# Will this change to a Trainium2 kernel pass its check?

The kernel runs 3 model parts in a row (gemma, jetmoe, whisper) on the 8 cores of one Trainium2 chip. It is written with Tile and Bass and kept as a source tree under src/, which a build step joins into one file. The check builds it, runs it in the instruction-level simulator with the race detector on, and compares the outputs with a reference. The source before the change passes.

## The change

~~~diff
--- a/src/common/stream.py
+++ b/src/common/stream.py
@@ -9,23 +9,24 @@
         self.sems = [tc.alloc_semaphore(f"stream{n}") for n in range(SEMAPHORES)]
     def restart(self):
         self.cursor = 0
-    def room(self, name, shape, dtype, fill=False):
+    def room(self, name, shape, dtype):
         t = self._next(name, shape, dtype)
-        if fill:
-            self.nc.vector.memset(t[:], 0.0)
-        else:
-            self.nc.vector.memset(t[0:1, 0, 0:1], 0.0)
+        self.nc.vector.memset(t[0:1, 0, 0:1], 0.0)
         return t
-    def _next(self, name, shape, dtype):
+    def later(self, name, shape, dtype):
+        at = self._take(shape, dtype)
+        return lambda: self.arena.raw(name, shape, dtype, at)
+    def _take(self, shape, dtype):
         need = width(dtype)
         for n in shape[1:]:
             need *= n
         need = (need + 63) // 64 * 64
         if self.cursor + need > self.size:
             self.cursor = 0
-        t = self.arena.raw(name, shape, dtype, self.base + self.cursor)
         self.cursor += need
-        return t
+        return self.base + self.cursor - need
+    def _next(self, name, shape, dtype):
+        return self.arena.raw(name, shape, dtype, self._take(shape, dtype))
     def load(self, name, shape, dtype, *sources):
         t = self._next(name, shape, dtype)
         sem = self.sems[self.turn % len(self.sems)]
--- a/src/jetmoe/combine.py
+++ b/src/jetmoe/combine.py
@@ -1,12 +1,12 @@
+from src.common.kernel import ALU
 from src.common.order import mm
-from src.jetmoe.config import D, SHARED_TILES, SLOT_TILES
+from src.jetmoe.config import BOTH, D
 def tile(k, i, slots, y, hsT, sd, send):
     at = slice(i * 128, i * 128 + 128)
     for n in range(0, D, 512):
         ps = k.acc([128, 512])
-        pairs = [(hsT[m][0:w, at], sd[m][0:w, n : n + 512]) for m, (_, w) in enumerate(SHARED_TILES)]
-        pairs += [(slots.back[m][0:w, i, :], y[m][0:w, n : n + 512]) for m, (_, w) in enumerate(SLOT_TILES)]
-        k.matmuls(ps[:], pairs)
-        k.evac(send[:, n : n + 512], ps[:])
-        yield mm(4, 512)
+        cut = slice(n, n + 512)
+        k.matmuls(ps[:], [(hsT[0][:, at], sd[:, cut]), (slots.back[:, i, :], y[0][:, cut]), (hsT[1][0:BOTH, at], y[1][0:BOTH, cut])])
+        k.nc.vector.tensor_tensor(send[:, cut], ps[:], send[:, cut], ALU.add)
+        yield mm(3, 512)
 
--- a/src/jetmoe/config.py
+++ b/src/jetmoe/config.py
@@ -5,10 +5,12 @@
 INNER = 2816
 FT = INNER // 128
 SHARED = 176
-SHARED_TILES = ((0, 128), (128, SHARED - 128))
+TOKENS = 512
 CAP = 160
+REST = CAP - 128
+BOTH = REST + SHARED - 128
 BLOCK = 384
-SLOT_TILES = ((0, 128), (128, CAP - 128))
+SLOT_TILES = ((0, 128), (128, REST))
 EPS = 1e-5
 CUTS = [(PARTS, 0, 128), (PARTS - 16, 128, WIDTH)]
 ALL8 = ("core_a", "core_b", "hbm")
--- a/src/jetmoe/gates.py
+++ b/src/jetmoe/gates.py
@@ -1,6 +1,6 @@
-from src.common.arena import BF16, F32
+from src.common.arena import BF16, F32, I32
 from src.common.kernel import ALU
-from src.jetmoe.config import CAP, SLOT_TILES, TT
+from src.jetmoe.config import CAP, TOKENS, TT
 class Slots:
     def __init__(self, k):
         self.g = k.place("m_small", [128, TT], BF16)
@@ -8,33 +8,35 @@
     def make(self, k):
         nc, c, g = k.nc, k.consts, self.g
         small = lambda dtype, at: k.place("m_small", [128, TT], dtype, at=at)
-        m, one, scan, pos = (small(F32, 32 * n) for n in (1, 2, 3, 4))
+        m, one, scan, self.pos = (small(F32, 32 * n) for n in (1, 2, 3, 4))
         nc.vector.tensor_scalar(m[:], g[:], 0.0, None, ALU.not_equal)
         nc.vector.memset(one[:], 1.0)
         nc.vector.tensor_tensor_scan(scan[:], one[:], m[:], 0.0, ALU.mult, ALU.add)
-        own, before = small(BF16, 160), small(BF16, 192)
+        own, before, all_ = small(BF16, 160), small(BF16, 192), small(BF16, 224)
         nc.vector.tensor_copy(own[:], m[:])
         nc.vector.tensor_tensor(before[:], scan[:], m[:], ALU.subtract)
+        nc.vector.tensor_copy(all_[:], scan[:])
         tri = k.place("m_tri", [128, 2, 128], BF16)
         nc.vector.tensor_scalar(tri[:, 0, :], c.ramp[:, 0:128], c.row[:, 0:1], None, ALU.is_ge)
         nc.vector.memset(tri[:, 1, :], 1.0)
         ps = k.tr([128, 8], F32)
         nc.tensor.matmul(ps[:, 0:TT], tri[:, 0, :], own[:], start=True, stop=False)
         nc.tensor.matmul(ps[:, 0:TT], tri[:, 1, :], before[:], start=False, stop=True)
-        nc.vector.tensor_tensor(pos[:], ps[:, 0:TT], m[:], ALU.mult)
-        nc.vector.tensor_scalar_add(pos[:], pos[:], -1.0)
+        nc.tensor.matmul(ps[:, TT : TT + 1], tri[:, 1, :], all_[:, TT - 1 : TT], start=True, stop=True)
+        nc.vector.tensor_tensor(self.pos[:], ps[:, 0:TT], m[:], ALU.mult)
+        nc.vector.tensor_scalar_add(self.pos[:], self.pos[:], -1.0)
+        count = k.place("m_small", [128, 1], I32, at=256)
+        nc.vector.tensor_copy(count[:], ps[:, TT : TT + 1])
+        self.count = nc.values_load(count[0:1, 0:1], min_val=0, max_val=TOKENS)
         wide = [128, TT, CAP]
         self.pick = k.place("m_pick", wide, BF16)
         nc.vector.tensor_tensor(
-            self.pick[:], c.ramp[:, 0:CAP].unsqueeze(1).broadcast_to(wide), pos[:].unsqueeze(2).broadcast_to(wide), ALU.is_equal)
-        scaled = k.place("m_scaled", wide, BF16)
-        nc.vector.tensor_tensor(scaled[:], self.pick[:], g[:].unsqueeze(2).broadcast_to(wide), ALU.mult)
-        self.back = []
-        for n, (at, w) in enumerate(SLOT_TILES):
-            ps = k.tr([128, TT, 128])
-            for i in range(TT):
-                nc.tensor.transpose(ps[0:w, i, :], scaled[:, i, at : at + w], c.ident[:])
-            b = k.place(f"m_back{n}", [128, TT, 128], BF16)
-            k.evac(b[0:w], ps[0:w])
-            self.back.append(b)
+            self.pick[:], c.ramp[:, 0:CAP].unsqueeze(1).broadcast_to(wide), self.pos[:].unsqueeze(2).broadcast_to(wide), ALU.is_equal)
+        self.scaled = k.place("m_scaled", wide, BF16)
+        nc.vector.tensor_tensor(self.scaled[:], self.pick[:], g[:].unsqueeze(2).broadcast_to(wide), ALU.mult)
+        ps = k.tr([128, TT, 128])
+        for i in range(TT):
+            nc.tensor.transpose(ps[:, i, :], self.scaled[:, i, 0:128], c.ident[:])
+        self.back = k.place("m_back", [128, TT, 128], BF16)
+        k.evac(self.back[:], ps[:])
 
--- a/src/jetmoe/layer.py
+++ b/src/jetmoe/layer.py
@@ -2,15 +2,15 @@
 from src.common.arena import BF16
 from src.common.kernel import ALU
 from src.common.order import Event
-from src.jetmoe import combine, dispatch, experts, gates, shared
-from src.jetmoe.config import BLOCKS, CAP, CUTS, D, EPS, FT, KT, PARTS, SHARED_TILES, TT, WIDTH
+from src.jetmoe import combine, dispatch, experts, overflow, shared
+from src.jetmoe.config import BLOCKS, CAP, CUTS, D, EPS, FT, KT, PARTS, TT, WIDTH
 SCATTERED, GATHERED = 8000, 6000
 class JetMoe:
     def __init__(self, k, gemma):
         self.k, self.gemma = k, gemma
         self.h_all = k.place("m_h_all", [128, TT, 2304], BF16)
-        self.send = [k.place("send", [128, D], BF16, at=4608 * (i % 2)) for i in range(TT)]
-        self.recv = [k.place("recv", [128, D], BF16, at=4608 * i) for i in range(TT)]
+        self.send = [k.place("m_send", [128, D], BF16, at=4096 * i) for i in range(TT)]
+        self.recv = [k.place("m_recv", [128, D], BF16, at=4096 * i) for i in range(TT)]
         self.hsT = [k.place(f"m_hsT{m}", [128, 512], BF16) for m in range(2)]
         self.y1 = k.place("g_own", [PARTS, TT, WIDTH], BF16)
         self.ready = [Event() for _ in range(TT)]
@@ -23,8 +23,8 @@
         k = self.k
         self.w = shared.load(k)
         self.blocks, self.down = experts.load(k)
+        self.sd = shared.load_down(k)
         k.stream.restart()
-        self.sd = shared.load_down(k)
     def take_over(self, round2):
         k, g = self.k, self.gemma
         def stage(i, landed, recv):
@@ -47,7 +47,7 @@
             hT = yield from shared.turned(k, self.h_all, i, self.gain)
             if hs is not None:
                 yield from shared.back(k, hs, i - 1, self.hsT)
-            hs = yield from shared.product(k, hT, i, self.w)
+            hs = yield from shared.product(k, hT, i, self.w, self.slots)
         yield 0, 800
         yield from shared.back(k, hs, TT - 1, self.hsT)
         k.line.fire(self.shared, 0)
@@ -60,6 +60,10 @@
         yield self.ready[TT - 1]
         yield from dispatch.taken(k, self.h_all, self.slots, self.gain, hgT)
         yield self.shared
+        for send in self.send:
+            k.nc.gpsimd.memset(send[:], 0.0)
+        overflow.add(k, self.slots, self.h_all, self.gain, self.send)
+        shared.load_rest(k, y[1])
         yield from experts.hidden(k, hgT, self.blocks, hid)
         yield from experts.shrink(k, hid, self.down, yT, y)
         exchange = round3()
--- /dev/null
+++ b/src/jetmoe/overflow.py
@@ -0,0 +1,57 @@
+from src.common.arena import BF16, F32
+from src.common.kernel import ACT, ALU
+from src.jetmoe.config import CAP, D, FT, KT, TOKENS, TT
+PASS = 128
+PASSES = -(-(TOKENS - CAP) // PASS)
+def add(k, slots, h_all, gain, send):
+    with k.tc.If(slots.count > CAP):
+        pos = k.place("o_pos", [128, TT], F32)
+        k.nc.vector.tensor_scalar_add(pos[:], slots.pos[:], -float(CAP))
+        with k.tc.For_i(0, PASSES):
+            one_pass(k, slots, pos, h_all, gain, send)
+            k.nc.vector.tensor_scalar_add(pos[:], pos[:], -float(PASS))
+def one_pass(k, slots, pos, h_all, gain, send):
+    nc, c = k.nc, k.consts
+    wide = [128, TT, PASS]
+    pick, scaled, back = (k.place("o_pick", wide, BF16, at=1024 * n) for n in range(3))
+    nc.vector.tensor_tensor(
+        pick[:], c.ramp[:, 0:PASS].unsqueeze(1).broadcast_to(wide), pos[:].unsqueeze(2).broadcast_to(wide), ALU.is_equal)
+    nc.vector.tensor_tensor(scaled[:], pick[:], slots.g[:].unsqueeze(2).broadcast_to(wide), ALU.mult)
+    ps = k.tr([128, TT, 128])
+    for i in range(TT):
+        nc.tensor.transpose(ps[:, i, :], scaled[:, i, :], c.ident[:])
+    nc.vector.tensor_copy(back[:], ps[:])
+    hgT = k.place("o_hgT", [128, KT, PASS], BF16)
+    for kt in range(KT):
+        ps = k.fold([128, PASS])
+        k.matmuls(ps[:], ((h_all[:, i, kt * 128 : kt * 128 + 128], pick[:, i, :]) for i in range(TT)))
+        nc.vector.tensor_scalar(hgT[:, kt, :], ps[:], gain[:, kt : kt + 1], None, ALU.mult)
+    sums = [k.acc([128, 4, PASS]) for _ in range(4)]
+    for f in range(FT):
+        w = [k.place("o_w", [128, KT, 128], BF16, at=4096 * n) for n in range(2)]
+        for t, name in zip(w, ("gate", "up")):
+            src = k.ins[f"jetmoe_w_{name}"][0].rearrange("(k p) f -> p k f", p=128)
+            nc.sync.dma_start(out=t[:], in_=src[:, :, f * 128 : f * 128 + 128])
+        down = k.place("o_w", [128, D], BF16, at=8192)
+        nc.sync.dma_start(out=down[:], in_=k.ins["jetmoe_w_down"][0][f * 128 : f * 128 + 128, :])
+        ps = k.fold([128, 2, PASS])
+        for n, t in enumerate(w):
+            k.matmuls(ps[:, n, :], ((t[:, kt, :], hgT[:, kt, :]) for kt in range(KT)))
+        act, hid = k.place("o_act", [128, PASS], F32), k.place("o_hid", [128, PASS], BF16)
+        nc.scalar.activation(act[:], ps[:, 0, :], ACT.Silu)
+        nc.vector.tensor_tensor(hid[:], act[:], ps[:, 1, :], ALU.mult)
+        for n in range(KT):
+            nc.tensor.matmul(sums[n // 4][:, n % 4, :], down[:, n * 128 : n * 128 + 128], hid[:], start=f == 0, stop=f == FT - 1, skip_group_check=True)
+    yT, y = k.place("o_w", [128, KT, PASS], BF16), k.place("o_w", [128, D], BF16, at=4096)
+    for n in range(4):
+        nc.vector.tensor_copy(yT[:, 4 * n : 4 * n + 4, :], sums[n][:])
+        ps = k.tr([128, 4, 128])
+        for j in range(4):
+            nc.tensor.transpose(ps[:, j, :], yT[:, 4 * n + j, :], c.ident[:])
+        nc.vector.tensor_copy(y[:, n * 512 : n * 512 + 512], ps[:].rearrange("p j d -> p (j d)"))
+    for i in range(TT):
+        for n in range(0, D, 512):
+            ps = k.acc([128, 512])
+            k.matmuls(ps[:], [(back[:, i, :], y[:, n : n + 512])])
+            nc.vector.tensor_tensor(send[i][:, n : n + 512], ps[:], send[i][:, n : n + 512], ALU.add)
+
--- a/src/jetmoe/shared.py
+++ b/src/jetmoe/shared.py
@@ -1,13 +1,15 @@
 from src.common.arena import BF16, F32
 from src.common.kernel import ACT, ALU
 from src.common.order import mm
-from src.jetmoe.config import D, KT, SHARED, SHARED_TILES
+from src.jetmoe.config import BOTH, CAP, D, KT, REST, SHARED
 def load(k):
     half = lambda n: lambda t: t[:, :, n, :]
     w = [(half(n), k.ins[f"jetmoe_w_{name}"].rearrange("(k p) f -> p k f", p=128)) for n, name in enumerate(("sg", "su"))]
     return k.stream.load("s_gu", [128, KT, 2, SHARED], BF16, *w)
 def load_down(k):
-    return [k.stream.load("s_sd", [n, D], BF16, k.ins["jetmoe_w_sd"][at : at + n, :]) for at, n in SHARED_TILES]
+    return k.stream.load("s_sd", [128, D], BF16, k.ins["jetmoe_w_sd"][0:128, :])
+def load_rest(k, y):
+    k.nc.sync.dma_start(out=y[REST:BOTH, :], in_=k.ins["jetmoe_w_sd"][128:SHARED, :])
 def turned(k, h_all, i, gain):
     hT = k.place("m_hT", [128, KT, 128], BF16, at=4096 * (i % 2))
     for a in range(0, KT, 8):
@@ -17,20 +19,22 @@
         k.nc.vector.tensor_tensor(hT[:, a : a + 8, :], ps[:], gain[:, a : a + 8].unsqueeze(2).broadcast_to([128, 8, 128]), ALU.mult)
         yield mm(8, 128)
     return hT
-def product(k, hT, i, w):
+def product(k, hT, i, w, slots):
     nc = k.nc
     ps = k.acc([128, 2, SHARED])
     k.matmuls(ps[:].rearrange("p n f -> p (n f)"), ((hT[:, kt, :], w[:, kt].rearrange("p n f -> p (n f)")) for kt in range(KT)))
     t = k.place("m_silu", [128, SHARED], F32, at=704 * (i % 2))
     nc.scalar.activation(t[:], ps[:, 0, :], ACT.Silu)
-    hs = k.place("m_hs", [128, SHARED], BF16, at=352 * (i % 2))
-    nc.vector.tensor_tensor(hs[:], t[:], ps[:, 1, :], ALU.mult)
+    hs = k.place("m_hs", [128, 128 + BOTH], BF16, at=416 * (i % 2))
+    nc.vector.tensor_tensor(hs[:, 0:128], t[:, 0:128], ps[:, 1, 0:128], ALU.mult)
+    nc.vector.tensor_tensor(hs[:, CAP : 128 + BOTH], t[:, 128:SHARED], ps[:, 1, 128:SHARED], ALU.mult)
+    nc.vector.tensor_copy(hs[:, 128:CAP], slots.scaled[:, i, 128:CAP])
     yield mm(KT, 2 * SHARED)
     return hs
 def back(k, hs, i, hsT):
     ps = k.tr([128, 2, 128])
-    for m, (at, n) in enumerate(SHARED_TILES):
-        k.nc.tensor.transpose(ps[0:n, m, :], hs[:, at : at + n], k.consts.ident[:])
+    for m, n in enumerate((128, BOTH)):
+        k.nc.tensor.transpose(ps[0:n, m, :], hs[:, m * 128 : m * 128 + n], k.consts.ident[:])
         k.evac(hsT[m][0:n, i * 128 : (i + 1) * 128], ps[0:n, m, :])
     yield 150
 
--- a/src/plan.py
+++ b/src/plan.py
@@ -7,18 +7,19 @@
     ("g_own", 3072), ("g_x1", 6144), ("g_y0", 3072), ("g_gain", 1536), ("g_row", 256), ("g_h", 1536), ("g_shard", 1152), ("row_junk", 768), ("row_sum", 1536),
     ("g_stat", 32),
 )
-SLOTS = (("m_small", 512), ("m_pick", 1280), ("m_back0", 1024), ("m_back1", 1024), ("m_hsT0", 1024), ("m_hsT1", 1024))
+SLOTS = (("m_small", 512), ("m_pick", 1280), ("m_scaled", 1280), ("m_back", 1024), ("m_hsT0", 1024), ("m_hsT1", 1024))
 ATTENTION = (
     ("g_qT", 2048), ("g_kT", 2048), ("g_v", 2048), ("g_mixT", 2048), ("cosT", 2048), ("sinT", 2048), ("cos_in", 1024), ("sin_in", 1024),
     ("g_rot", 4096), ("g_th", 3072), ("g_p", 3072), ("g_pT", 1536), ("g_cs", 1024), ("g_soft", 128),
 )
-FFN = (("g_hid", 9216), ("g_gelu", 4096), ("gap", 8320), ("m_tri", 512), ("m_scaled", 1280), ("m_hs", 704), ("m_silu", 1408))
-EXPERT = (("m_hgT", 5120), ("m_hidT", 7040), ("m_y", 8192), ("m_act", 1280))
+FFN = (("g_hid", 9216), ("g_gelu", 4096), ("gap", 8320), ("m_tri", 512), ("m_hs", 832), ("m_silu", 1408))
+EXPERT = (("m_hgT", 5120), ("m_hidT", 7040), ("m_y", 8192), ("m_act", 1280), ("w_x", 4608))
+OVERFLOW = (("o_w", 12288), ("o_pick", 3072), ("o_hgT", 4096), ("o_act", 512), ("o_hid", 256), ("o_pos", 32))
 WHISPER = (
-    ("w_x", 1536), ("w_hT", 1920), ("w_qT", 576), ("w_kT", 576), ("w_v", 640), ("w_sc", 1920), ("w_p", 3072), ("w_pT", 2304), ("w_mix", 640),
+    ("w_hT", 1920), ("w_qT", 576), ("w_kT", 576), ("w_v", 640), ("w_sc", 1920), ("w_p", 3072), ("w_pT", 2304), ("w_mix", 640),
     ("w_mixT", 576), ("w_part", 2560), ("w_hid", 960), ("w_small", 512), ("w_st", 64), ("w_tail", 192), ("w_mask", 384),
 )
-TRAFFIC = (("w_h", 3 * 3072), ("w_recv", 3 * 2560), ("w_every", 512))
+TRAFFIC = (("w_h", 2 * 3072), ("w_recv", 3 * 2560), ("w_every", 512))
 def stack(spans, base, items):
     for name, size in items:
         spans[name] = (base, size)
@@ -30,13 +31,16 @@
     for items in (CONSTS, ROWS, SLOTS, (("w_ckT", 4608), ("w_cv", 3840), ("send", 9216), ("recv", 18432))):
         at = stack(s, at, items)
     regions = (
-        ((("g_hT", 18432),), (("m_h_all", 18432),), TRAFFIC),
+        ((("g_hT", 18432),), (("m_h_all", 18432),), (("m_recv", 16384),), TRAFFIC),
         (ATTENTION, FFN, EXPERT, WHISPER, (("c_tmp", 1024), ("c_tmp2", 32))),
     )
     for region in regions:
         at = max(stack(s, at, items) for items in region)
     s["c_mask"] = (s["m_hsT0"][0], 1536)
     s["vec_rows"] = (s["send"][0], 256)
+    s["m_send"] = (s["send"][0], 16384)
+    s["w_h0"] = (s["g_x1"][0], 3072)
+    stack(s, s["m_hidT"][0], OVERFLOW)
     s["m_hT"], s["m_yT"] = (s["m_y"][0], 8192), (s["m_hgT"][0], 5120)
     s["every_y1"] = (s["send"][0], 9216 + 18432)
     s["g_junk"] = (s["send"][0] + 4608, 4608)
--- a/src/schedule.py
+++ b/src/schedule.py
@@ -35,8 +35,14 @@
         moe = JetMoe(k, gemma)
         moe.load()
         whisper.load()
-        every = k.stream.room("every", [128, 8, 4, WIDTH], BF16, fill=True)
+        every = k.stream.later("every", [128, 8, 4, WIDTH], BF16)
         rounds = k.exchange
+        def filled_with_zeros(t):
+            for r in range(8):
+                k.nc.gpsimd.memset(t[:, r], 0.0)
+            y0_room.append(t)
+            return t
+        y0_room = []
         def main():
             gemma.prepare()
             yield from gemma.attend(rounds.open([*gemma.recv[0:4], gemma.hT], 8), whisper.memory.turn())
@@ -48,7 +54,7 @@
             second = rounds.open([*gemma.recv[4:8], moe.h_all], 8)
             k.line.spawn(moe.share(), rank=8)
             yield from gemma.outer(second, moe.take_over(second))
-            yield from moe.main(lambda: rounds.open([*moe.recv, whisper.h_all[0], every], 6))
+            yield from moe.main(lambda: rounds.open([*moe.recv, whisper.h_all[0], filled_with_zeros(every())], 6))
             yield moe.finished[0]
             yield from whisper.main(rounds.current, moe.y1[0:64, 0, :], handed, last_round, crossing)
         every_y1, filled = [], Event()
@@ -61,7 +67,7 @@
             k.line.fire(filled, 0)
         def handed():
             k.line.spawn(room_for_y1(), rank=4)
-            k.line.spawn(collected(k, rounds.current, gemma.rows.y0, every, outs[0]), rank=4, delay=5000)
+            k.line.spawn(collected(k, rounds.current, gemma.rows.y0, y0_room[0], outs[0]), rank=4, delay=5000)
         def last_round():
             yield filled
             rounds.open([*whisper.buffers, *every_y1], SENDS + 1)
--- a/src/whisper/layer.py
+++ b/src/whisper/layer.py
@@ -9,7 +9,7 @@
         self.k = k
         self.memory = memory.Memory(k)
         self.remembered = Event()
-        self.h_all = [k.place("w_h", [128, BLOCKS * WIDTH], BF16, at=3072 * i) for i in range(3)]
+        self.h_all = [k.place("w_h0", [128, BLOCKS * WIDTH], BF16), *(k.place("w_h", [128, BLOCKS * WIDTH], BF16, at=3072 * i) for i in range(2))]
         self.recv = [k.place("w_recv", [128, D], BF16, at=2560 * i) for i in range(3)]
         self.every = k.place("w_every", [128, 8, 16], F32)
         self.buffers = [*self.h_all, *self.recv, self.every]
@@ -50,7 +50,7 @@
         k, c = self.k, self.cols
         nc = k.nc
         mask = selfattn.mask(k)
-        xs = [k.place("g_x1", [128, WIDTH], F32, at=1536 * i)[0:PARTS, :] for i in range(4)]
+        xs = [k.place("w_x", [128, WIDTH], F32, at=1536 * (i % 3))[0:PARTS, :] for i in range(4)]
         st = [k.place("g_row", [128, 8], F32, at=32 * i) for i in range(3)]
         nc.vector.memset(xs[0], 0.0)
         for p, a, b in CUTS:
~~~

## Review

The diff moves tiles in src/plan.py, adds src/jetmoe/overflow.py with a branch and a loop, and delays the placement of the tile every. This look reads src/plan.py: in which order are the spans laid out, and which names share bytes with send, recv, w_h and the regions?

~~~text
$ cat -n src/plan.py | sed -n '1,44p'
1	from src.common.arena import KB, SBUF_BYTES
2	CONSTS = (
3	    ("c_ramp", 1024), ("c_row", 32), ("c_ident", 256), ("c_ident32", 512), ("c_fold", 480), ("c_fold0", 480), ("c_fold1", 480),
4	    ("c_same", 512), ("vec_cols", 256), ("w_rows", 256), ("w_cols", 384), ("w_bv", 640), ("w_bias", 2304),
5	)
6	ROWS = (
7	    ("g_own", 3072), ("g_x1", 6144), ("g_y0", 3072), ("g_gain", 1536), ("g_row", 256), ("g_h", 1536), ("g_shard", 1152), ("row_junk", 768), ("row_sum", 1536),
8	    ("g_stat", 32),
9	)
10	SLOTS = (("m_small", 512), ("m_pick", 1280), ("m_back0", 1024), ("m_back1", 1024), ("m_hsT0", 1024), ("m_hsT1", 1024))
11	ATTENTION = (
12	    ("g_qT", 2048), ("g_kT", 2048), ("g_v", 2048), ("g_mixT", 2048), ("cosT", 2048), ("sinT", 2048), ("cos_in", 1024), ("sin_in", 1024),
13	    ("g_rot", 4096), ("g_th", 3072), ("g_p", 3072), ("g_pT", 1536), ("g_cs", 1024), ("g_soft", 128),
14	)
15	FFN = (("g_hid", 9216), ("g_gelu", 4096), ("gap", 8320), ("m_tri", 512), ("m_scaled", 1280), ("m_hs", 704), ("m_silu", 1408))
16	EXPERT = (("m_hgT", 5120), ("m_hidT", 7040), ("m_y", 8192), ("m_act", 1280))
17	WHISPER = (
18	    ("w_x", 1536), ("w_hT", 1920), ("w_qT", 576), ("w_kT", 576), ("w_v", 640), ("w_sc", 1920), ("w_p", 3072), ("w_pT", 2304), ("w_mix", 640),
19	    ("w_mixT", 576), ("w_part", 2560), ("w_hid", 960), ("w_small", 512), ("w_st", 64), ("w_tail", 192), ("w_mask", 384),
20	)
21	TRAFFIC = (("w_h", 3 * 3072), ("w_recv", 3 * 2560), ("w_every", 512))
22	def stack(spans, base, items):
23	    for name, size in items:
24	        spans[name] = (base, size)
25	        base += (size + 31) // 32 * 32
26	    return base
27	def sbuf_map():
28	    s = {}
29	    at = 0
30	    for items in (CONSTS, ROWS, SLOTS, (("w_ckT", 4608), ("w_cv", 3840), ("send", 9216), ("recv", 18432))):
31	        at = stack(s, at, items)
32	    regions = (
33	        ((("g_hT", 18432),), (("m_h_all", 18432),), TRAFFIC),
34	        (ATTENTION, FFN, EXPERT, WHISPER, (("c_tmp", 1024), ("c_tmp2", 32))),
35	    )
36	    for region in regions:
37	        at = max(stack(s, at, items) for items in region)
38	    s["c_mask"] = (s["m_hsT0"][0], 1536)
39	    s["vec_rows"] = (s["send"][0], 256)
40	    s["m_hT"], s["m_yT"] = (s["m_y"][0], 8192), (s["m_hgT"][0], 5120)
41	    s["every_y1"] = (s["send"][0], 9216 + 18432)
42	    s["g_junk"] = (s["send"][0] + 4608, 4608)
43	    s["ring"] = (at, (SBUF_BYTES - at) // 64 * 64)
44	    return s
~~~

src/plan.py line 1 imports SBUF_BYTES from src/common/arena.py. This look reads that file: how does a raw placement turn into a Tile tile?

~~~text
$ cat -n src/common/arena.py | sed -n '1,35p'
1	import concourse.bass as bass
2	from concourse import mybir
3	F32 = mybir.dt.float32
4	BF16 = mybir.dt.bfloat16
5	I32 = mybir.dt.int32
6	KB = 1024
7	SBUF_BYTES = 206 * KB
8	BANK = 2 * KB
9	def width(dtype):
10	    return 2 if dtype == BF16 else 4
11	class Arena:
12	    def __init__(self, tc, stack, spans):
13	        self.tc, self.spans = tc, spans
14	        self.pool = stack.enter_context(tc.tile_pool(name="arena", bufs=1))
15	        self.banks = stack.enter_context(tc.tile_pool(name="banks", bufs=1, space=bass.MemoryType.PSUM))
16	        self.turn = {}
17	        self.count = 0
18	    def place(self, name, shape, dtype, at=0):
19	        offset, size = self.spans[name]
20	        need = width(dtype)
21	        for n in shape[1:]:
22	            need *= n
23	        assert at + need <= size, f"{name}: {at} + {need} > {size}"
24	        assert offset + size <= SBUF_BYTES, f"{name} ends at {offset + size}"
25	        return self.raw(name, shape, dtype, offset + at)
26	    def raw(self, name, shape, dtype, offset):
27	        self.count += 1
28	        full = [128, *shape[1:]]
29	        t = self.pool.tile(full, dtype, name=f"{name}_{self.count}", offset=offset)
30	        return t
31	    def bank(self, ring, shape, dtype=F32):
32	        i = self.turn.get(ring, 0)
33	        self.turn[ring] = i + 1
34	        self.count += 1
35	        return self.banks.tile([128, *shape[1:]], dtype, name=f"ps{self.count}", offset=ring[i % len(ring)] * BANK)
~~~

src/common/arena.py line 29 makes a new pool tile at a fixed offset. This look reads src/schedule.py: in what order do the placements and the exchange rounds come?

~~~text
$ cat -n src/schedule.py | sed -n '1,74p'
1	from contextlib import ExitStack
2	from concourse import mybir
3	from src.common.arena import BF16
4	from src.common.kernel import Kernel
5	from src.common.order import Event, Timeline
6	from src.gemma.config import BLOCKS, PARTS, WIDTH
7	from src.gemma.layer import Gemma
8	from src.jetmoe.gates import Slots
9	from src.jetmoe.layer import JetMoe
10	from src.plan import sbuf_map
11	from src.whisper.layer import SENDS, Whisper
12	E = mybir.EngineType
13	def collected(k, exchange, mine, every, out):
14	    columns = out.shape[1]
15	    k.nc.scalar.copy(every[0:PARTS, 0], mine[0:PARTS])
16	    exchange.to_first(every[0:PARTS], mine[0:PARTS])
17	    for b in range(BLOCKS):
18	        w = min(WIDTH, columns - b * WIDTH)
19	        for i in range(4):
20	            rows = out[i * 128 : (i + 1) * 128, b * WIDTH : b * WIDTH + w].rearrange("(r a) n -> a r n", a=16)
21	            k.nc.sync.dma_start(out=rows, in_=every[b * 16 : b * 16 + 16, :, i, 0:w])
22	    yield 0
23	def run(tc, ins, outs):
24	    with ExitStack() as stack:
25	        k = Kernel(tc, stack, sbuf_map(), ins, outs)
26	        k.line = Timeline()
27	        gemma, whisper = Gemma(k), Whisper(k)
28	        gemma.load_vectors()
29	        gemma.load()
30	        whisper.memory.load()
31	        gemma.rows.load()
32	        slots = Slots(k)
33	        whisper.load_vectors()
34	        gemma.load_ffn()
35	        moe = JetMoe(k, gemma)
36	        moe.load()
37	        whisper.load()
38	        every = k.stream.room("every", [128, 8, 4, WIDTH], BF16, fill=True)
39	        rounds = k.exchange
40	        def main():
41	            gemma.prepare()
42	            yield from gemma.attend(rounds.open([*gemma.recv[0:4], gemma.hT], 8), whisper.memory.turn())
43	            yield from whisper.remember(gemma.cols[:, 54:57])
44	            slots.make(k)
45	            moe.slots = slots
46	            whisper.prepare()
47	            yield from gemma.inner()
48	            second = rounds.open([*gemma.recv[4:8], moe.h_all], 8)
49	            k.line.spawn(moe.share(), rank=8)
50	            yield from gemma.outer(second, moe.take_over(second))
51	            yield from moe.main(lambda: rounds.open([*moe.recv, whisper.h_all[0], every], 6))
52	            yield moe.finished[0]
53	            yield from whisper.main(rounds.current, moe.y1[0:64, 0, :], handed, last_round, crossing)
54	        every_y1, filled = [], Event()
55	        def room_for_y1():
56	            yield moe.finished[3]
57	            every_y1.append(k.place("every_y1", [128, 8, 4, WIDTH], BF16))
58	            for r in range(8):
59	                k.nc.vector.memset(every_y1[0][:, r], 0.0)
60	                yield 0, 500
61	            k.line.fire(filled, 0)
62	        def handed():
63	            k.line.spawn(room_for_y1(), rank=4)
64	            k.line.spawn(collected(k, rounds.current, gemma.rows.y0, every, outs[0]), rank=4, delay=5000)
65	        def last_round():
66	            yield filled
67	            rounds.open([*whisper.buffers, *every_y1], SENDS + 1)
68	        def crossing():
69	            k.line.spawn(collected(k, rounds.current, moe.y1, every_y1[0], outs[1]), rank=4)
70	        k.line.spawn(main(), rank=5)
71	        with tc.manual_schedule(engines={E.PE, E.Pool, E.Activation, E.DVE}):
72	            k.line.run()
73	            rounds.close()
74	        print(f"PE timeline: {k.line.now / 1e3:.0f} us, waiting {k.line.stalls / 1e3:.0f} us")
~~~

The diff changes the m_send and m_recv placements in the constructor of JetMoe. This look reads src/jetmoe/layer.py: when are h_all, send and recv placed, filled and read?

~~~text
$ cat -n src/jetmoe/layer.py | sed -n '1,77p'
1	from src.common import rows
2	from src.common.arena import BF16
3	from src.common.kernel import ALU
4	from src.common.order import Event
5	from src.jetmoe import combine, dispatch, experts, gates, shared
6	from src.jetmoe.config import BLOCKS, CAP, CUTS, D, EPS, FT, KT, PARTS, SHARED_TILES, TT, WIDTH
7	SCATTERED, GATHERED = 8000, 6000
8	class JetMoe:
9	    def __init__(self, k, gemma):
10	        self.k, self.gemma = k, gemma
11	        self.h_all = k.place("m_h_all", [128, TT, 2304], BF16)
12	        self.send = [k.place("send", [128, D], BF16, at=4608 * (i % 2)) for i in range(TT)]
13	        self.recv = [k.place("recv", [128, D], BF16, at=4608 * i) for i in range(TT)]
14	        self.hsT = [k.place(f"m_hsT{m}", [128, 512], BF16) for m in range(2)]
15	        self.y1 = k.place("g_own", [PARTS, TT, WIDTH], BF16)
16	        self.ready = [Event() for _ in range(TT)]
17	        self.finished = [Event() for _ in range(TT)]
18	        self.shared = Event()
19	    @property
20	    def gain(self):
21	        return self.gemma.cols[:, 36:54]
22	    def load(self):
23	        k = self.k
24	        self.w = shared.load(k)
25	        self.blocks, self.down = experts.load(k)
26	        k.stream.restart()
27	        self.sd = shared.load_down(k)
28	    def take_over(self, round2):
29	        k, g = self.k, self.gemma
30	        def stage(i, landed, recv):
31	            landed()
32	            k.line.hold(8)
33	            yield from g.rows.last(i, recv)
34	            x = g.rows.y0[0:PARTS, i, :]
35	            h = k.place("g_h", [128, WIDTH], BF16, at=768 * (i % 2))
36	            yield from rows.rms(k, h[0:PARTS, :], x, g.rows.st[4 + i], CUTS, D, EPS)
37	            arrived = round2.gather_rows(self.h_all[:, i, :], h[0:PARTS, :], BLOCKS)
38	            k.line.hold()
39	            yield 100, GATHERED
40	            arrived()
41	            k.line.fire(self.ready[i], 0)
42	        return stage
43	    def share(self):
44	        k, hs = self.k, None
45	        for i in range(TT):
46	            yield self.ready[i]
47	            hT = yield from shared.turned(k, self.h_all, i, self.gain)
48	            if hs is not None:
49	                yield from shared.back(k, hs, i - 1, self.hsT)
50	            hs = yield from shared.product(k, hT, i, self.w)
51	        yield 0, 800
52	        yield from shared.back(k, hs, TT - 1, self.hsT)
53	        k.line.fire(self.shared, 0)
54	    def main(self, round3):
55	        k = self.k
56	        hgT = k.place("m_hgT", [128, KT, CAP], BF16)
57	        hid = k.place("m_hidT", [128, FT, CAP], BF16)
58	        yT = k.place("m_yT", [128, KT, CAP], BF16)
59	        y = [k.place("m_y", [128, D], BF16, at=4096 * m) for m in range(2)]
60	        yield self.ready[TT - 1]
61	        yield from dispatch.taken(k, self.h_all, self.slots, self.gain, hgT)
62	        yield self.shared
63	        yield from experts.hidden(k, hgT, self.blocks, hid)
64	        yield from experts.shrink(k, hid, self.down, yT, y)
65	        exchange = round3()
66	        for i in range(TT):
67	            yield from combine.tile(k, i, self.slots, y, self.hsT, self.sd, self.send[i])
68	            landed = exchange.scatter(self.recv[i][:], self.send[i][:])
69	            k.line.spawn(self.finish(i, landed), rank=1 if i == 0 else 4, delay=SCATTERED)
70	    def finish(self, i, landed):
71	        k = self.k
72	        landed()
73	        ps = k.fold([128, WIDTH])[0:PARTS, :]
74	        rows.fold(k, ps, self.recv[i], BLOCKS, WIDTH, D)
75	        k.nc.vector.tensor_tensor(self.y1[0:PARTS, i, :], ps, self.gemma.rows.y0[0:PARTS, i, :], ALU.add)
76	        yield 800
77	        k.line.fire(self.finished[i], 0)
~~~

src/schedule.py line 51 opens round 3 inside moe.main, where sd is read after it. The hazards are the ring bytes of every against sd, the rows of y[1] and the If in src/jetmoe/overflow.py. The ring fills from gemma.load on, at src/schedule.py line 29. Which loads does src/gemma/layer.py make?

~~~text
$ cat -n src/gemma/layer.py | sed -n '1,80p'
1	from src.common.arena import BF16
2	from src.common.order import Event
3	from src.gemma import attention, ffn, front, qkv, stages
4	from src.gemma.config import BLOCKS, D, FT, KT, TT
5	SCATTERED, GATHERED = 8000, 6000
6	class Gemma:
7	    def __init__(self, k):
8	        self.k = k
9	        self.front, self.rows = front.Front(k), stages.Rows(k)
10	        self.qT, self.kT = (k.place(n, [128, 2, 512], BF16) for n in ("g_qT", "g_kT"))
11	        self.v = k.place("g_v", [128, TT, 256], BF16)
12	        self.mixT = k.place("g_mixT", [128, 2, 512], BF16)
13	        self.hid = k.place("g_hid", [128, FT, 512], BF16)
14	        self.send = [k.place("send", [128, D], BF16, at=4608 * (i % 2)) for i in range(8)]
15	        self.recv = [k.place("recv", [128, D], BF16, at=4608 * (i % 4)) for i in range(8)]
16	        self.hT = k.place("g_hT", [128, TT, 8, 288], BF16)
17	        self.ready = [Event() for _ in range(TT)]
18	        self.done = [Event() for _ in range(TT)]
19	    def load(self):
20	        k, s = self.k, self.k.stream
21	        w = lambda n: s.load(f"g_{n}", [128, KT, 256], BF16, k.ins[f"gemma_w_{n}"].rearrange("(k p) f -> p k f", p=128))
22	        self.front.load(0)
23	        self.wv = w("v")
24	        self.front.load(1)
25	        self.wk, self.wq = w("k"), w("q")
26	        self.front.load(2)
27	        self.front.load(3)
28	        self.front.room()
29	        self.wo = s.load("g_o", [128, 2, D], BF16, k.ins["gemma_w_o"].rearrange("(k p) d -> p k d", p=128))
30	    def load_vectors(self):
31	        self.gains = front.gains(self.k)
32	        self.tabs = qkv.tables(self.k)
33	    def prepare(self):
34	        self.cols = front.columns(self.k, self.gains)
35	        self.mask = attention.mask(self.k)
36	    def load_ffn(self):
37	        self.blocks, self.down = ffn.load_hidden(self.k), ffn.load_down(self.k)
38	    def attend(self, round1, meanwhile):
39	        k, f = self.k, self.front
40	        p = {}
41	        def group(g):
42	            for w, out in ((self.wk, self.kT), (self.wq, self.qT)):
43	                yield from qkv.rotated(k, w, f.xT[g], self.tabs, g, out)
44	        def rows_out(i):
45	            attention.mix(k, p[i], self.v, f.rs, i, self.mixT)
46	            yield 1000
47	            yield from ffn.to_rows(k, self.mixT, lambda f, n: self.wo[:, f, n : n + ffn.CHUNK], i, self.send[i], range(D))
48	            landed = round1.scatter(self.recv[i][:], self.send[i][:])
49	            k.line.spawn(self.middle(i, landed, round1), rank=1, delay=SCATTERED)
50	        for i in (0, 1):
51	            f.squares(i)
52	            yield from f.transpose(i, self.cols)
53	        f.scales(0)
54	        for i in (0, 1):
55	            yield from qkv.values(k, self.wv, f.xT[0], i, self.v)
56	        yield from qkv.fill(k, self.tabs, f.rs, 0)
57	        yield from group(0)
58	        for i in (2, 3):
59	            f.squares(i)
60	            yield from f.transpose(i, self.cols)
61	        p.update(attention.weights(k, self.qT, self.kT, self.mask, (0, 1)))
62	        yield 600
63	        for i in (2, 3):
64	            yield from qkv.values(k, self.wv, f.xT[1], i, self.v)
65	        f.scales(1)
66	        yield from rows_out(0)
67	        yield from rows_out(1)
68	        yield from qkv.fill(k, self.tabs, f.rs, 1)
69	        yield from group(1)
70	        p.update(attention.weights(k, self.qT, self.kT, self.mask, (2, 3)))
71	        yield 1200
72	        yield from meanwhile
73	        yield from rows_out(2)
74	        yield from rows_out(3)
75	    def middle(self, i, landed, round1):
76	        k = self.k
77	        landed()
78	        arrivals = []
79	        send = lambda shard: arrivals.append(round1.gather(self.hT[:, i], shard))
80	        yield from self.rows.middle(i, self.recv[i], self.cols[:, 18:36], send)
~~~

This look asks for all stream loads in src: which ring bytes do the expert weights, sd, the whisper weights and every take?

~~~text
$ grep -rnE 'stream\.|s\.load\(|\.load\(|\.room\(|restart|nc\.sync|dma_start' src
src/jetmoe/gates.py:7:        k.nc.gpsimd.dma_start(out=self.g[:], in_=k.ins["jetmoe_gates"].rearrange("(i p) o -> p (i o)", p=128))
src/jetmoe/experts.py:11:            gate_up.append(k.stream.load(f"m_{name}", [128, KT, w], BF16, src))
src/jetmoe/experts.py:15:        down.append(k.stream.load("m_down", [128, FT, w], BF16, src))
src/jetmoe/layer.py:24:        self.w = shared.load(k)
src/jetmoe/layer.py:25:        self.blocks, self.down = experts.load(k)
src/jetmoe/layer.py:26:        k.stream.restart()
src/jetmoe/shared.py:8:    return k.stream.load("s_gu", [128, KT, 2, SHARED], BF16, *w)
src/jetmoe/shared.py:10:    return [k.stream.load("s_sd", [n, D], BF16, k.ins["jetmoe_w_sd"][at : at + n, :]) for at, n in SHARED_TILES]
src/whisper/selfattn.py:7:    w = {n: k.stream.load(f"w_{n}", [128, KT, MINE], BF16, k.ins[f"whisper_w_{n}"].rearrange("(k p) f -> p k f", p=128)) for n in "qkv"}
src/whisper/selfattn.py:9:    o = k.stream.load(
src/whisper/cross.py:7:    q = k.stream.load("w_cq", [128, KT, MINE], BF16, k.ins["whisper_w_cq"].rearrange("(k p) f -> p k f", p=128))
src/whisper/cross.py:9:    o = k.stream.load(
src/whisper/layer.py:18:        self.w, self.wo = selfattn.load(k)
src/whisper/layer.py:19:        self.wcq, self.wco = cross.load(k)
src/whisper/layer.py:20:        self.up, self.down = ffn.load(k)
src/whisper/layer.py:22:        self.raw, self.bias = vectors.load(self.k), vectors.over_rows(self.k)
src/whisper/layer.py:78:        nc.sync.dma_start(out=k.outs[2][:, :], in_=self.h_all[0][0:96, 0:D])
src/whisper/vectors.py:14:        nc.gpsimd.dma_start(out=rows[at : at + full, :], in_=src[0 : full * 128].rearrange("(k p) -> k p", p=128))
src/whisper/vectors.py:16:            nc.gpsimd.dma_start(out=rows[at + full : at + full + 1, 0 : n % 128], in_=src[full * 128 : n].rearrange("(o d) -> o d", o=1))
src/whisper/memory.py:13:        self.mem = s.load("mem", [128, RT, D], BF16, k.ins["whisper_mem"].rearrange("(f p) d -> p f d", p=128))
src/whisper/memory.py:14:        self.w = [s.load(f"w_{n}", [128, KT, MINE], BF16, k.ins[f"whisper_w_{n}"].rearrange("(k p) f -> p k f", p=128)) for n in ("ck", "cv")]
src/whisper/memory.py:15:        self.memT = s.room("memT", [128, KT, FRAMES], BF16)
src/whisper/memory.py:16:        k.nc.scalar.dma_start(out=self.bias[:], in_=k.ins["whisper_b_cv"][0:MINE].partition_broadcast(128))
src/whisper/ffn.py:5:    up = k.stream.load("w_up", [128, KT, HIDDEN], BF16, k.ins["whisper_w_up"].rearrange("(k p) f -> p k f", p=128))
src/whisper/ffn.py:6:    down = k.stream.load("w_down", [128, FT, D], BF16, k.ins["whisper_w_down"].rearrange("(f p) d -> p f d", p=128))
src/schedule.py:21:            k.nc.sync.dma_start(out=rows, in_=every[b * 16 : b * 16 + 16, :, i, 0:w])
src/schedule.py:29:        gemma.load()
src/schedule.py:30:        whisper.memory.load()
src/schedule.py:31:        gemma.rows.load()
src/schedule.py:36:        moe.load()
src/schedule.py:37:        whisper.load()
src/schedule.py:38:        every = k.stream.room("every", [128, 8, 4, WIDTH], BF16, fill=True)
src/gemma/layer.py:21:        w = lambda n: s.load(f"g_{n}", [128, KT, 256], BF16, k.ins[f"gemma_w_{n}"].rearrange("(k p) f -> p k f", p=128))
src/gemma/layer.py:22:        self.front.load(0)
src/gemma/layer.py:24:        self.front.load(1)
src/gemma/layer.py:26:        self.front.load(2)
src/gemma/layer.py:27:        self.front.load(3)
src/gemma/layer.py:28:        self.front.room()
src/gemma/layer.py:29:        self.wo = s.load("g_o", [128, 2, D], BF16, k.ins["gemma_w_o"].rearrange("(k p) d -> p k d", p=128))
src/gemma/front.py:13:        self.x.append(self.k.stream.load("x", [128, D], BF16, self.k.ins["gemma_x"][i * 128 : (i + 1) * 128, :]))
(50 lines in all)
~~~

src/jetmoe/layer.py line 25 calls experts.load. This look reads src/jetmoe/experts.py: how many bytes do the blocks and down tiles take in the ring, and which partitions of y[1] does shrink write?

~~~text
$ cat -n src/jetmoe/experts.py | sed -n '1,46p'
1	from src.common.arena import BF16, F32
2	from src.common.kernel import ACT, ALU
3	from src.common.order import mm
4	from src.jetmoe.config import BLOCK, CAP, D, FT, INNER, KT, SLOT_TILES
5	def load(k):
6	    gate_up, down = [], []
7	    for f in range(0, INNER, BLOCK):
8	        w = min(BLOCK, INNER - f)
9	        for name in ("gate", "up"):
10	            src = k.ins[f"jetmoe_w_{name}"][0].rearrange("(k p) f -> p k f", p=128)[:, :, f : f + w]
11	            gate_up.append(k.stream.load(f"m_{name}", [128, KT, w], BF16, src))
12	    for n in range(0, D, BLOCK):
13	        w = min(BLOCK, D - n)
14	        src = k.ins["jetmoe_w_down"][0].rearrange("(f p) d -> p f d", p=128)[:, :, n : n + w]
15	        down.append(k.stream.load("m_down", [128, FT, w], BF16, src))
16	    return [gate_up[n : n + 2] for n in range(0, len(gate_up), 2)], down
17	def hidden(k, hgT, blocks, hid):
18	    nc = k.nc
19	    for f in range(FT):
20	        b, at = divmod(f, 3)
21	        ps = k.acc([128, 2, CAP])
22	        for n, w in enumerate(blocks[b]):
23	            k.matmuls(ps[:, n, :], ((w[:, kt, at * 128 : at * 128 + 128], hgT[:, kt, :]) for kt in range(KT)))
24	        t = k.place("m_act", [128, CAP], F32, at=640 * (f % 2))
25	        nc.scalar.activation(t[:], ps[:, 0, :], ACT.Silu)
26	        nc.vector.tensor_tensor(hid[:, f, :], t[:], ps[:, 1, :], ALU.mult)
27	        yield mm(2 * KT, CAP)
28	def shrink(k, hid, down, yT, y):
29	    nc = k.nc
30	    for n in range(KT):
31	        b, at = divmod(n, 3)
32	        ps = k.acc([128, CAP])
33	        k.matmuls(ps[:], ((down[b][:, f, at * 128 : at * 128 + 128], hid[:, f, :]) for f in range(FT)))
34	        k.evac(yT[:, n, :], ps[:])
35	        yield mm(FT, CAP)
36	        if n % 4 == 1 and n > 4:
37	            yield from rows(k, yT, y, n - 5)
38	    yield 0, 400
39	    yield from rows(k, yT, y, KT - 4)
40	def rows(k, yT, y, n):
41	    for (at, w), out in zip(SLOT_TILES, y):
42	        ps = k.tr([128, 4, 128])
43	        for j in range(4):
44	            k.nc.tensor.transpose(ps[0:w, j, :], yT[:, n + j, at : at + w], k.consts.ident[:])
45	        k.evac(out[0:w, n * 128 : n * 128 + 512], ps[0:w].rearrange("p j d -> p (j d)"))
46	        yield 250
~~~

src/jetmoe/experts.py lines 7 to 15 and 45 show the block loads of FT and KT tiles, and that shrink writes y[1] rows below w. In the changed kernel the ring position of sd follows the loads of gemma, of whisper.memory and of the experts. This look asks for the shapes and constants of those loads under src/gemma, src/whisper and src/jetmoe.

~~~text
$ grep -rnE '^(D|KT|FT|TT|RT|INNER|HIDDEN|MINE|FRAMES|PARTS|WIDTH|BLOCKS?|SENDS|CHUNK|SHARED|CAP|[A-Z, ]+) = |load\(\s*$|^ +f?"w_(o|co)|(room|load)\("' src
src/jetmoe/experts.py:15:        down.append(k.stream.load("m_down", [128, FT, w], BF16, src))
src/jetmoe/config.py:2:D = 2048
src/jetmoe/config.py:3:KT = D // 128
src/jetmoe/config.py:4:TT = 4
src/jetmoe/config.py:5:INNER = 2816
src/jetmoe/config.py:6:FT = INNER // 128
src/jetmoe/config.py:7:SHARED = 176
src/jetmoe/config.py:9:CAP = 160
src/jetmoe/config.py:10:BLOCK = 384
src/jetmoe/config.py:12:EPS = 1e-5
src/jetmoe/config.py:13:CUTS = [(PARTS, 0, 128), (PARTS - 16, 128, WIDTH)]
src/jetmoe/config.py:15:SPEC = {
src/jetmoe/layer.py:7:SCATTERED, GATHERED = 8000, 6000
src/jetmoe/shared.py:8:    return k.stream.load("s_gu", [128, KT, 2, SHARED], BF16, *w)
src/jetmoe/shared.py:10:    return [k.stream.load("s_sd", [n, D], BF16, k.ins["jetmoe_w_sd"][at : at + n, :]) for at, n in SHARED_TILES]
src/whisper/selfattn.py:5:HIDE = -1e6
src/whisper/selfattn.py:9:    o = k.stream.load(
src/whisper/selfattn.py:10:        "w_o", [128, 3, 640], BF16, (lambda t: t[:, 0:2, :], src[0:256, :].rearrange("(m p) d -> p m d", p=128)),
src/whisper/cross.py:7:    q = k.stream.load("w_cq", [128, KT, MINE], BF16, k.ins["whisper_w_cq"].rearrange("(k p) f -> p k f", p=128))
src/whisper/cross.py:9:    o = k.stream.load(
src/whisper/cross.py:10:        "w_co", [128, 3, D], BF16, (lambda t: t[:, 0:2, :], src[0:256, :].rearrange("(m p) d -> p m d", p=128)),
src/whisper/config.py:1:D = 1280
src/whisper/config.py:2:KT = D // 128
src/whisper/config.py:3:TOK = 96
src/whisper/config.py:4:HEADS = 5
src/whisper/config.py:5:MINE = HEADS * 64
src/whisper/config.py:6:FRAMES = 768
src/whisper/config.py:7:RT = FRAMES // 128
src/whisper/config.py:8:HIDDEN = 640
src/whisper/config.py:9:FT = HIDDEN // 128
src/whisper/config.py:10:EPS = 1e-5
src/whisper/config.py:11:SCALE = 0.125
src/whisper/config.py:12:TILES = ((0, 128), (128, 128), (256, 64))
src/whisper/config.py:13:CHUNK = 320
src/whisper/config.py:14:BLOCKS, WIDTH = 4, 384
src/whisper/config.py:15:PARTS = BLOCKS * 16
src/whisper/config.py:16:CUTS = ((PARTS, 0, 128), (PARTS - 16, 128, WIDTH))
src/whisper/config.py:17:GROUP = ("core_a", "core_b")
src/whisper/config.py:19:SPEC = {
src/whisper/layer.py:6:SCATTERED, GATHERED, SENDS = 5000, 5000, 7
(94 lines in all)
~~~

The loads of the gemma feed-forward lie in src/gemma/ffn.py, whose load_hidden and load_down are called from src/gemma/layer.py line 37. This look asks how many tiles they take from the stream and of which shapes.

~~~text
$ cat -n src/gemma/ffn.py | sed -n '1,39p'
1	from src.common.arena import BF16, F32
2	from src.common.kernel import ACT, ALU
3	from src.common.order import mm
4	from src.common.rows import moving
5	from src.gemma.config import D, FT, KT, TOK
6	CHUNK = 384
7	def to_rows(k, innerT, weight, i, send, columns):
8	    for n in range(columns.start, columns.stop, CHUNK):
9	        ps = k.acc([128, CHUNK])
10	        blocks = [weight(f, n) for f in range(innerT.shape[1])]
11	        yield from k.steps(ps[:], ((innerT[:, f, i * 128 : (i + 1) * 128], w) for f, w in enumerate(blocks)), CHUNK, 9)
12	        k.evac(send[:, n - columns.start : n - columns.start + CHUNK], ps[:])
13	def load_hidden(k):
14	    blocks = []
15	    for b in range(3):
16	        pair = []
17	        for name in ("gate", "up"):
18	            src = k.ins[f"gemma_w_{name}"].rearrange("(k p) f -> p k f", p=128)[:, :, b * 384 : (b + 1) * 384]
19	            pair.append(k.stream.load(f"g_{name}", [128, KT, 384], BF16, src))
20	        blocks.append(pair)
21	    return blocks
22	def load_down(k):
23	    src = k.ins["gemma_w_down"].rearrange("(f p) d -> p f d", p=128)
24	    blocks = [k.stream.load("g_down", [128, FT, CHUNK], BF16, src[:, :, n : n + CHUNK]) for n in range(0, D, CHUNK)]
25	    return lambda f, n: blocks[n // CHUNK][:, f, :]
26	def hidden(k, hT, blocks, fs, tiles, hid):
27	    nc, n = k.nc, 128 * len(tiles)
28	    at = slice(tiles.start * 128, tiles.stop * 128)
29	    for f in fs:
30	        b, j = divmod(f, 3)
31	        cut = slice(j * 128, j * 128 + 128)
32	        banks = []
33	        for w in blocks[b]:
34	            ps = k.acc([128, TOK])
35	            yield from k.steps(ps[:, 0:n], ((w[:, kt, cut], moving(hT, kt, tiles)) for kt in range(KT)), n)
36	            banks.append(ps)
37	        t = k.place("g_gelu", [128, TOK], F32, at=2048 * (f % 2))
38	        nc.scalar.activation(t[:, 0:n], banks[0][:, 0:n], ACT.Gelu_apprx_tanh)
39	        nc.vector.tensor_tensor(hid[:, f, at], t[:, 0:n], banks[1][:, 0:n], ALU.mult)
~~~

src/gemma/ffn.py lines 13 to 25 give six gate and up tiles and the down tiles; the whisper tiles of src/whisper add up from their shapes. The rows after src/gemma/front.py:13 were cut off. Which further stream calls and shapes lie in src/gemma, and which constants are in its config?

~~~text
$ grep -rnE 'stream|\.room\(|s\.load|dma_start|^(D|KT|FT|TT|TOK|BLOCKS|PARTS|WIDTH|INNER|BLOCKS, WIDTH|HEADS) ?=|= k\.place' src/gemma
src/gemma/stages.py:13:            self.gain[name] = k.place("g_gain", [PARTS, WIDTH], BF16, at=768 * n)
src/gemma/stages.py:29:        h = k.place("g_h", [128, WIDTH], BF16, at=768 * (i % 2))
src/gemma/stages.py:32:        out = k.place("g_shard", [128, 288], BF16, at=576 * (i % 2))
src/gemma/config.py:1:D = 2304
src/gemma/config.py:2:KT = D // 128
src/gemma/config.py:3:TOK = 512
src/gemma/config.py:4:TT = TOK // 128
src/gemma/config.py:7:FT = HIDDEN // 128
src/gemma/config.py:9:BLOCKS, WIDTH = 6, 384
src/gemma/config.py:10:PARTS = BLOCKS * 16
src/gemma/layer.py:11:        self.v = k.place("g_v", [128, TT, 256], BF16)
src/gemma/layer.py:12:        self.mixT = k.place("g_mixT", [128, 2, 512], BF16)
src/gemma/layer.py:13:        self.hid = k.place("g_hid", [128, FT, 512], BF16)
src/gemma/layer.py:16:        self.hT = k.place("g_hT", [128, TT, 8, 288], BF16)
src/gemma/layer.py:20:        k, s = self.k, self.k.stream
src/gemma/layer.py:21:        w = lambda n: s.load(f"g_{n}", [128, KT, 256], BF16, k.ins[f"gemma_w_{n}"].rearrange("(k p) f -> p k f", p=128))
src/gemma/layer.py:28:        self.front.room()
src/gemma/layer.py:29:        self.wo = s.load("g_o", [128, 2, D], BF16, k.ins["gemma_w_o"].rearrange("(k p) d -> p k d", p=128))
src/gemma/front.py:10:        self.sums = k.place("g_stat", [128, 8], F32)
src/gemma/front.py:13:        self.x.append(self.k.stream.load("x", [128, D], BF16, self.k.ins["gemma_x"][i * 128 : (i + 1) * 128, :]))
src/gemma/front.py:15:        self.xT = [self.k.stream.room("xT", [128, KT, 256], BF16) for _ in range(2)]
src/gemma/front.py:18:        junk = k.place("g_junk", [128, D], BF16)
src/gemma/front.py:34:    rows = k.place("vec_rows", [128, 128], BF16)
src/gemma/front.py:37:        nc.scalar.dma_start(out=rows[at : at + n, :], in_=ins[name][0 : n * 128].rearrange("(k p) -> k p", p=128))
src/gemma/front.py:38:    nc.scalar.dma_start(out=rows[56:57, 0:64], in_=ins["whisper_b_ck"][256:320].rearrange("(o d) -> o d", o=1))
src/gemma/front.py:44:    cols = k.place("vec_cols", [128, 57], F32)
src/gemma/attention.py:7:    m = k.place("c_mask", [128, 384], F32)
src/gemma/attention.py:19:        th = k.place("g_th", [128, 384], F32, at=1536 * (i % 2))
src/gemma/attention.py:21:        p = k.place("g_p", [128, 384], BF16, at=768 * i)
src/gemma/attention.py:38:    pT = k.place("g_pT", [128, 3, 128], BF16, at=768 * (i % 2))
src/gemma/ffn.py:19:            pair.append(k.stream.load(f"g_{name}", [128, KT, 384], BF16, src))
src/gemma/ffn.py:24:    blocks = [k.stream.load("g_down", [128, FT, CHUNK], BF16, src[:, :, n : n + CHUNK]) for n in range(0, D, CHUNK)]
src/gemma/ffn.py:37:        t = k.place("g_gelu", [128, TOK], F32, at=2048 * (f % 2))
src/gemma/qkv.py:9:        raw = k.place(f"{name}_in", [128, TT, 128], BF16)
src/gemma/qkv.py:10:        nc.scalar.dma_start(out=raw[:], in_=k.ins[f"gemma_{name}"].rearrange("(i p) e -> p i e", p=128))
src/gemma/qkv.py:18:            scaled = k.place("g_cs", [128, 128], F32, at=512 * (j % 2))
~~~

The ring sums from these shapes put sd at 73216 to 77312 and every at 62720 to 87296, so the memset of every must follow the last read of sd in combine. It lies on Pool ahead of the scatters. Does src/common/order.py put finish(0), which waits for a scatter, before combine of tile 3 on PE?

~~~text
$ cat -n src/common/order.py | sed -n '1,42p'
1	from math import inf
2	GHZ = 1.95
3	def mm(count, columns):
4	    return count * max(columns / GHZ, 30)
5	class Event:
6	    def __init__(self):
7	        self.at = inf
8	class Timeline:
9	    def __init__(self):
10	        self.now, self.threads, self.stalls, self.held = 0.0, [], 0.0, inf
11	    def spawn(self, stage, rank, delay=0.0):
12	        self.threads.append([self.now + delay, rank, stage])
13	    def fire(self, event, delay):
14	        event.at = self.now + delay
15	    def hold(self, rank=inf):
16	        self.held = rank
17	    def _ready(self, thread):
18	        if thread[1] >= self.held:
19	            return inf
20	        return thread[0].at if isinstance(thread[0], Event) else thread[0]
21	    def run(self):
22	        while self.threads:
23	            soon = min(self._ready(t) for t in self.threads)
24	            assert soon < inf, "every stage waits for an event that no stage fires"
25	            if soon > self.now:
26	                self.stalls += soon - self.now
27	                self.now = soon
28	            thread = min((t for t in self.threads if self._ready(t) <= self.now), key=lambda t: t[1])
29	            try:
30	                said = next(thread[2])
31	            except StopIteration:
32	                self.threads.remove(thread)
33	                continue
34	            if isinstance(said, Event):
35	                thread[0] = said
36	            else:
37	                cost, delay = said if isinstance(said, tuple) else (said, 0.0)
38	                self.now += cost
39	                thread[0] = self.now + delay
40	def run(stage):
41	    for _ in stage:
42	        pass
~~~

src/common/order.py line 4 gives mm(3, 512) as 3 * 512 / 1.95 or 788, so twelve such steps after tile 0 take 9452, past the 8000 delay of finish(0). src/jetmoe/layer.py line 74 calls rows.fold on recv[i] in finish. This look reads src/common/rows.py: which engine reads the received tile there, and does the fold lie on the ordered PE queue?

~~~text
$ cat -n src/common/rows.py | sed -n '1,55p'
1	from src.common.arena import BF16, F32
2	from src.common.kernel import ACT, ALU
3	from src.common.norms import rstd
4	ROWS = 16
5	def own(k, tile, source, blocks, width):
6	    mine = source.rearrange("(i r a) d -> r a i d", r=8, a=ROWS)[k.ds(k.pool_id, 1)]
7	    for b in range(blocks):
8	        k.nc.gpsimd.dma_start(
9	            out=tile[b * ROWS : (b + 1) * ROWS], in_=mine[:, :, :, b * width : (b + 1) * width].rearrange("o a i n -> (o a) i n"))
10	def spread(k, tile, vector, blocks, width):
11	    for b in range(blocks):
12	        w = min(width, vector.shape[0] - b * width)
13	        k.nc.gpsimd.dma_start(out=tile[b * ROWS : (b + 1) * ROWS, 0:w], in_=vector[b * width : b * width + w].partition_broadcast(ROWS))
14	def fold(k, out, recv, blocks, width, columns):
15	    for b in range(blocks):
16	        w = min(width, columns - b * width)
17	        k.nc.tensor.matmul(
18	            out[:, 0:w], k.consts.fold_at(ROWS * b, out.shape[0]), recv[:, b * width : b * width + w],
19	            start=b == 0, stop=b == blocks - 1)
20	def totals(k, parts):
21	    ps = k.tr([128, 1], F32)
22	    p = parts[0].shape[0]
23	    k.matmuls(ps[0:p, :], ((k.consts.same_row[0:p, 0:p], one) for one in parts))
24	    return ps[0:p, :]
25	def residual(k, new, y, old, gain, st, width, eps):
26	    nc, p = k.nc, new.shape[0]
27	    junk = k.place("row_junk", [128, y.shape[1]], BF16)
28	    nc.scalar.activation(junk[0:p, :], y, ACT.Square, accum_out=st[0:p, 0:1])
29	    yield 0, 700
30	    rstd(nc, st[0:p, 1:2], totals(k, [st[0:p, 0:1]]), width, eps)
31	    t = k.place("row_sum", [128, y.shape[1]], F32)[0:p, :]
32	    nc.vector.scalar_tensor_tensor(t, y, st[0:p, 1:2], gain, ALU.mult, ALU.mult)
33	    nc.vector.tensor_tensor(new, t, old, ALU.add)
34	def rms(k, h, x, st, cuts, width, eps):
35	    nc, p = k.nc, x.shape[0]
36	    junk = k.place("row_junk", [128, x.shape[1]], BF16)
37	    if len(cuts) > 1:
38	        nc.vector.memset(st[0:p, 2 : 2 + len(cuts)], 0.0)
39	    for n, (q, a, b) in enumerate(cuts):
40	        nc.scalar.activation(junk[0:q, a:b], x[0:q, a:b], ACT.Square, accum_out=st[0:q, 2 + n : 3 + n])
41	    yield 100, 2600
42	    rstd(nc, st[0:p, 5:6], totals(k, [st[0:p, 2 + n : 3 + n] for n in range(len(cuts))]), width, eps)
43	    nc.vector.tensor_scalar(h, x, st[0:p, 5:6], None, ALU.mult)
44	def shard(k, out, h, gain, blocks, width):
45	    nc, p, n = k.nc, h.shape[0], width // 128
46	    ps = k.tr([128, n, p])
47	    for j in range(n):
48	        nc.tensor.transpose(ps[:, j, :], h[:, j * 128 : (j + 1) * 128], k.consts.ident[0:p, 0:p])
49	    shape = [128, n, blocks, ROWS]
50	    nc.vector.tensor_tensor(
51	        out.rearrange("p (j b a) -> p j b a", j=n, b=blocks), ps[:].rearrange("p j (b a) -> p j b a", b=blocks),
52	        gain.unsqueeze(3).broadcast_to(shape), ALU.mult)
53	def moving(hT, kt, tiles):
54	    b, j = divmod(kt, 3)
55	    return hT[:].rearrange("p i r (j b a) -> p j b i r a", j=3, b=6)[:, j, b, tiles.start : tiles.stop]
~~~

The fold is on the tensor queue at src/common/rows.py line 17. sd ends up under every, and the fold of finish(0) comes ahead of the last read of sd on PE. The PSUM start flag for the count and the branch paths stay open. Does the build find the cycle?

## Verdict

1. The change loads sd before the restart and writes every at round 3. Before, sd lay at ring bytes 0 to 8192 and every at 70912 to 95488, apart.
2. The new ring has 96256 bytes. After the gemma and memory loads, s_gu ends at 66560; the expert blocks wrap twice and end at 69632; the down tiles wrap once and end at 73216. sd takes 73216 to 77312. The whisper weights end at 62720, so every takes 62720 to 87296, over sd.
3. sd is written earlier, so Tile makes the memset of every wait for its last reader, combine of tile 3. Pool is in manual order: memset, then scatters.
4. After tile 0, finish(0) has delay 8000 and rank 1, ahead of main with rank 5. A combine step is 3 * 512 / 1.95 = 788, and the last of twelve is due at 11 * 788 = 8668. So the fold of finish(0) precedes that step on PE.
5. Cycle: fold waits for recv[0], its scatter for the memset, the memset for the last read of sd, that read for the fold.
6. y[1]: closed, shrink writes rows 0 to 31, load_rest 32 to 79. The If, loop and PSUM start flags stay open, with less weight.

Forecast: deadlock.

## The check

~~~text
tile_stack_gemma_jetmoe_whisper.py: 34 modules, 1515 lines
E   concourse.bass_interp.DeadlockException: Deadlock detected!
E   Tile every_690_5776 (needed by I-5777, InstMemset from src/schedule.py:42) is waiting for a slot of tag 'offset=177376 bytes=24576 bufs=1 align_bytes=32' of pool 'arena' (bufs=1); live tiles on the bytes of that tag's free slots: s_sd_131_763.
E   If tiles on the same bytes must be live at the same time, give one of them other bytes, for example with offset= or a larger ring window.
Core 0 deadlocked waiting for tile slot every_690_5776 (space=SB, bytes=3145728, tag=Some("offset=177376 bytes=24576 bufs=1 align_bytes=32_arena_95")) in I-5777
(cores stuck: [0]; every core's waits and its program are in check.log)
1 failed
~~~

## Finding the cause

The build found a deadlock: the memset of every waits for its slot at offset 177376, which is the ring base 114656 plus 62720, while s_sd is live on those bytes. The ring sums show no free run of 24576 bytes beside sd at 73216, so this try moves sd to the ring start. Does the kernel pass with sd loaded after the restart?

The message names the memset of every at offset 177376, in src/schedule.py line 42, and the live tile s_sd. The change moved shared.load_down in src/jetmoe/layer.py ahead of k.stream.restart(), so sd lies at ring bytes 73216 to 77312, inside the 62720 to 87296 that every takes after the whisper weights. The memset stands on the ordered Pool queue ahead of the scatters of round 3 and must wait for the last read of sd in combine. The fold of finish(0), due at 8000 after tile 0, stands on PE before the last combine step, due at 8668, and it waits for the first scatter. So the memset waits for sd, sd for the fold, and the fold for the memset. After the restart sd takes 0 to 4096 and every 66816 to 91392, inside 96256.

~~~diff
--- a/src/jetmoe/layer.py
+++ b/src/jetmoe/layer.py
@@ -23,8 +23,8 @@
         k = self.k
         self.w = shared.load(k)
         self.blocks, self.down = experts.load(k)
+        k.stream.restart()
         self.sd = shared.load_down(k)
-        k.stream.restart()
     def take_over(self, round2):
         k, g = self.k, self.gemma
         def stage(i, landed, recv):
~~~

The build likely orders every behind the last expert down tiles, which shrink has finished with before round 3, and finds no cycle. The check likely passes. The If and loop of the overflow and the third matmul in the count bank remain the less certain parts.

~~~text
tile_stack_gemma_jetmoe_whisper.py: 34 modules, 1515 lines
Relative error of output 0 in the simulator: 6.394e-03
Relative error of output 1 in the simulator: 7.468e-03
Relative error of output 2 in the simulator: 9.029e-03
1 passed
~~~

The fix was run again with one part left out at a time (lines of the changed kernel):
- src/jetmoe/layer.py:26: needed; without it: E   concourse.bass_interp.DeadlockException: Deadlock detected!
- src/jetmoe/layer.py:27: not needed, the check passes without it.

What is left of the fix, which passes:

~~~diff
--- a/src/jetmoe/layer.py
+++ b/src/jetmoe/layer.py
@@ -23,6 +23,7 @@
         k = self.k
         self.w = shared.load(k)
         self.blocks, self.down = experts.load(k)
+        k.stream.restart()
         self.sd = shared.load_down(k)
         k.stream.restart()
     def take_over(self, round2):
~~~

## Why

In the changed src/jetmoe/layer.py, sd is loaded before k.stream.restart(), so by the ring sums it takes bytes 73216 to 77312, inside the 62720 to 87296 of every. The build stopped with "Deadlock detected!": the memset of every, src/schedule.py line 42, waited for its slot while s_sd was live. That memset is traced before combine reads sd, and on Pool ahead of the scatters. By the timeline sums, the fold of finish(0) precedes the last combine step on PE and closes the cycle through the first scatter; no run isolates that part. With a restart added ahead of the sd load the check passed, with or without the second restart; without the added one it deadlocked.

In these runs, sd under every failed, while sd at the ring start, on bytes apart from every, held, as in the source before the change.

Read before the verdict: src/plan.py:1-44, src/common/arena.py:1-35, src/schedule.py:1-74, src/jetmoe/layer.py:1-77, src/gemma/layer.py:1-80, src/jetmoe/experts.py:1-46, src/gemma/ffn.py:1-39, src/common/order.py:1-42, src/common/rows.py:1-55.
